# Will this change to a Trainium2 kernel pass its check?

The kernel runs 3 model parts in a row (lintf, moonenc, read2) on the 8 cores of one Trainium2 chip. It is written with Tile and Bass and kept as a source tree under src/, which a build step joins into one file. The check builds it, runs it in the instruction-level simulator with the race detector on, and compares the outputs with a reference. The source before the change passes.

## The change

~~~diff
--- a/src/moonenc/config.py
+++ b/src/moonenc/config.py
@@ -8,5 +8,5 @@
 ROW = 64
 PE_A, AC_A, DV_A, PO_A = 5, 5, 12, 1
 PE_B, AC_B, DV_B = 4, 1, 5
-PE_C, AC_C, DV_C, PO_C = 8, 5, 9, 1
+PE_C, AC_C, DV_C, PO_C = 9, 6, 9, 1
 
--- a/src/moonenc/mlp.py
+++ b/src/moonenc/mlp.py
@@ -12,39 +12,46 @@
     pe0, dv0 = l * C.PE_C, l * C.DV_C
     pe.wait_ge(T.land_mix[l], 16)
     x = M.mixA[:].rearrange("p s e -> p (s e)").rearrange("p (c b) -> p b c", b=4)
-    out = banks.half(K.pairs, 0)
-    mm.turn(pe, K.c.ident, [(out[: C.KP, b * C.OWN : (b + 1) * C.OWN], x[:, b, :]) for b in range(4)]).then_inc(T.peC, 1)
-    dve.wait_ge(T.peC, pe0 + 1)
-    dve.tensor_copy(M.mT[:].rearrange("p b t -> p (b t)"), out[: C.KP, : 4 * C.OWN]).then_inc(T.dvC, 1)
+    for n in range(2):
+        out = banks.half(K.pairs, 7 * n)
+        mm.turn(pe, K.c.ident, [(out[: C.KP, b * C.OWN : (b + 1) * C.OWN], x[:, 2 * n + b, :]) for b in range(2)]).then_inc(T.peC, 1)
+    for n, engine in enumerate((dve, K.act)):
+        src, dst = banks.half(K.pairs, 7 * n)[: C.KP, : 2 * C.OWN], M.mT[:, 2 * n : 2 * n + 2, :].rearrange("p b t -> p (b t)")
+        engine.wait_ge(T.peC, pe0 + n + 1)
+        if n == 0:
+            dve.tensor_copy(dst, src).then_inc(T.dvC, 1)
+        else:
+            K.act.activation(dst, src, AF.Copy).then_inc(T.acC, 1)
     wait_load(K, f"wo{l}")
     warm.spin(pe, K.c.ident, banks.bank(K.pairs, 6), 2)
     pe.wait_ge(T.dvC, dv0 + 1)
+    pe.wait_ge(T.acC, l * C.AC_C + 1)
     acc = banks.bank(K.pairs, 1)[: C.OWN, : C.D]
     mm.chain(pe, acc, [(M.mT[:, b, :], M.w["o"][:, b, :]) for b in range(C.KB)]).then_inc(T.peC, 1)
-    dve.wait_ge(T.peC, pe0 + 2)
+    dve.wait_ge(T.peC, pe0 + 3)
     dve.tensor_tensor(M.x[:], acc, M.x0 if l == 0 else M.x[:], OP.add).then_inc(T.dvC, 1)
     dve.wait_ge(T.dvC, dv0 + 2)
     meanwhile()
     normed.rows(K, M.x[:], T.dvC, T.poC, l * C.PO_C, dv0 + 2)
-    normed.turned(K, M.hM, C.GAIN + 2 * l + 1, 1, T.peC, T.acC, T.dvC, pe0 + 2, l * C.AC_C, dv0 + 2)
+    normed.turned(K, M.hM, C.GAIN + 2 * l + 1, 1, T.peC, T.acC, T.dvC, pe0 + 3, l * C.AC_C + 1, dv0 + 2)
 def hidden(K, l):
     pe, act, M, T = K.pe, K.act, K.m, K.mm
     wait_load(K, f"up{l}")
     wait_load(K, f"b_up{l}")
     warm.spin(pe, K.c.ident, banks.bank(K.pairs, 6), 2)
-    pe.wait_ge(T.dvC, l * C.DV_C + 8)
-    pe.wait_ge(T.acC, l * C.AC_C + 2)
     m = 0
     for g, count in enumerate(C.UP):
         acc = banks.bank(K.pairs, 4 + g)
         for n in range(count):
-            pairs = []
-            for b in range(C.KB):
+            for b in normed.ORDER:
+                if m + n == 0:
+                    normed.wait_block(K, b, T.acC, T.dvC, l * C.AC_C + 1, l * C.DV_C + 2)
                 k = C.KP + (b == C.KB - 1)
-                pairs.append((M.up[:k, b, :].rearrange("p (c m) -> p m c", m=C.HB)[:, m + n, :], M.hM[:k, b, :]))
-            last = mm.chain(pe, acc[:, n * C.OWN : (n + 1) * C.OWN], pairs)
+                w = M.up[:k, b, :].rearrange("p (c m) -> p m c", m=C.HB)[:, m + n, :]
+                out = acc[:, n * C.OWN : (n + 1) * C.OWN]
+                last = pe.matmul(out, w, M.hM[:k, b, :], start=b == 0, stop=b == 3, skip_group_check=True)
         last.then_inc(T.peC, 1)
-        act.wait_ge(T.peC, l * C.PE_C + 5 + g)
+        act.wait_ge(T.peC, l * C.PE_C + 6 + g)
         dst = M.hid[:, m : m + count, :].rearrange("p m t -> p (m t)")
         act.activation(dst, acc[:, : count * C.OWN], AF.Gelu_apprx_tanh).then_inc(T.acC, 1)
         m += count
@@ -58,10 +65,10 @@
     wait_load(K, f"dn{l}")
     m = 0
     for g, count in enumerate(C.UP):
-        pe.wait_ge(T.acC, l * C.AC_C + 3 + g)
+        pe.wait_ge(T.acC, l * C.AC_C + 4 + g)
         last = mm.chain(pe, acc, [(M.hid[:, m + n, :], M.dn[:, m + n, :]) for n in range(count)], start=False, stop=g == 2)
         m += count
     last.then_inc(T.peC, 1)
-    dve.wait_ge(T.peC, l * C.PE_C + 8)
+    dve.wait_ge(T.peC, l * C.PE_C + 9)
     dve.tensor_tensor(M.x[:] if l == 0 else M.y[:], acc, M.x[:], OP.add).then_inc(T.dvC, 1)
 
--- a/src/moonenc/normed.py
+++ b/src/moonenc/normed.py
@@ -33,4 +33,7 @@
                 K.dve.tensor_scalar(dst, src, g, None, OP.mult).then_inc(mark, 1)
             else:
                 K.act.activation(dst, src, AF.Copy, scale=g).then_inc(mark, 1)
+ORDER = (0, 2, 1, 3)
+def wait_block(K, b, ac, dv, ac0, dv0):
+    K.pe.wait_ge(dv if b < 2 else ac, dv0 + 5 + b if b < 2 else ac0 + b - 1)
 
--- a/src/moonenc/project.py
+++ b/src/moonenc/project.py
@@ -1,7 +1,8 @@
-from src.common import banks, exchange, mm
+from src.common import banks, exchange
 from src.common.names import AF, OP
 from src.common.stream import RING
 from src.moonenc import config as C
+from src.moonenc import normed
 from src.order import N
 def tables(K):
     pool, c, M = K.pool, K.c, K.mm
@@ -11,12 +12,15 @@
     pool.tensor_copy(c.turn[:, 1], c.turn_raw[:]).then_inc(M.vec, 1)
 def sums(K, l):
     pe, M, T = K.pe, K.m, K.mm
-    pe.wait_ge(T.dvA, l * C.DV_A + 6)
-    pe.wait_ge(T.acA, l * C.AC_A + 2)
     for n, name in enumerate("qkv"):
         load = N[f"m.w{name}{l}"]
         pe.wait_ge(K.ring[load % RING], 16 * (load // RING + 1))
-        mm.chain(pe, banks.bank(K.pairs, 2 + n)[: C.OWN, : C.D], [(M.hT[:, b, :], M.w[name][:, b, :]) for b in range(C.KB)]).then_inc(T.peA, 1)
+        out = banks.bank(K.pairs, 2 + n)[: C.OWN, : C.D]
+        for b in normed.ORDER:
+            if n == 0:
+                normed.wait_block(K, b, T.acA, T.dvA, l * C.AC_A, l * C.DV_A)
+            last = pe.matmul(out, M.hT[:, b, :], M.w[name][:, b, :], start=b == 0, stop=b == 3)
+        last.then_inc(T.peA, 1)
 def turn_by_position(K, l):
     act, dve, pool, M, T = K.act, K.dve, K.pool, K.m, K.mm
     pe0, ac0, dv0 = l * C.PE_A, l * C.AC_A, l * C.DV_A
--- a/src/order.py
+++ b/src/order.py
@@ -10,7 +10,7 @@
     ("lm", "land_h3", 16), ("lm", "out_h", 64), "r.tab0", "m.wq0", "m.wk0", "m.wv0",
     ("lm", "land_p3", 16), ("lm", "out_p", 64), "m.wo0", "r.tab1",
     ("mm", "land_qkv0", 16), ("mm", "out_qkv0", 16), "m.dn0", "m.wq1", "m.wk1", "m.wv1",
-    ("mm", "land_mix0", 16), ("mm", "out_mix0", 16), "r.tab2", ("mm", "peC", 2), "m.wo1", ("mm", "peC", 7), "m.up1", "m.b_up1",
+    ("mm", "land_mix0", 16), ("mm", "out_mix0", 16), "r.tab2", ("mm", "peC", 3), "m.wo1", ("mm", "peC", 8), "m.up1", "m.b_up1",
     ("mm", "land_qkv1", 16), ("mm", "out_qkv1", 16), "m.dn1", "r.tab3",
     ("mm", "land_mix1", 16), ("mm", "out_mix1", 16), "r.tab4", "r.tab5", "r.gate", "r.up", "r.wd", "r.g_m", "r.g_out",
 )
~~~

## Review

The diff splits the transposes in src/moonenc/mlp.py into two halves, at banks.half(K.pairs, 0) and banks.half(K.pairs, 7), and shifts counts on peC and acC. This look reads the whole file as it stands before the change: which waits and increments does it hold, and which banks does it write?

~~~text
$ cat -n src/moonenc/mlp.py | sed -n '1,75p'
1	from src.common import banks, mm, warm
2	from src.common.names import AF, OP, P
3	from src.common.stream import RING
4	from src.moonenc import config as C
5	from src.moonenc import normed
6	from src.order import N
7	def wait_load(K, name):
8	    n = N["m." + name]
9	    K.pe.wait_ge(K.ring[n % RING], 16 * (n // RING + 1))
10	def merge(K, l, meanwhile):
11	    pe, dve, M, T = K.pe, K.dve, K.m, K.mm
12	    pe0, dv0 = l * C.PE_C, l * C.DV_C
13	    pe.wait_ge(T.land_mix[l], 16)
14	    x = M.mixA[:].rearrange("p s e -> p (s e)").rearrange("p (c b) -> p b c", b=4)
15	    out = banks.half(K.pairs, 0)
16	    mm.turn(pe, K.c.ident, [(out[: C.KP, b * C.OWN : (b + 1) * C.OWN], x[:, b, :]) for b in range(4)]).then_inc(T.peC, 1)
17	    dve.wait_ge(T.peC, pe0 + 1)
18	    dve.tensor_copy(M.mT[:].rearrange("p b t -> p (b t)"), out[: C.KP, : 4 * C.OWN]).then_inc(T.dvC, 1)
19	    wait_load(K, f"wo{l}")
20	    warm.spin(pe, K.c.ident, banks.bank(K.pairs, 6), 2)
21	    pe.wait_ge(T.dvC, dv0 + 1)
22	    acc = banks.bank(K.pairs, 1)[: C.OWN, : C.D]
23	    mm.chain(pe, acc, [(M.mT[:, b, :], M.w["o"][:, b, :]) for b in range(C.KB)]).then_inc(T.peC, 1)
24	    dve.wait_ge(T.peC, pe0 + 2)
25	    dve.tensor_tensor(M.x[:], acc, M.x0 if l == 0 else M.x[:], OP.add).then_inc(T.dvC, 1)
26	    dve.wait_ge(T.dvC, dv0 + 2)
27	    meanwhile()
28	    normed.rows(K, M.x[:], T.dvC, T.poC, l * C.PO_C, dv0 + 2)
29	    normed.turned(K, M.hM, C.GAIN + 2 * l + 1, 1, T.peC, T.acC, T.dvC, pe0 + 2, l * C.AC_C, dv0 + 2)
30	def hidden(K, l):
31	    pe, act, M, T = K.pe, K.act, K.m, K.mm
32	    wait_load(K, f"up{l}")
33	    wait_load(K, f"b_up{l}")
34	    warm.spin(pe, K.c.ident, banks.bank(K.pairs, 6), 2)
35	    pe.wait_ge(T.dvC, l * C.DV_C + 8)
36	    pe.wait_ge(T.acC, l * C.AC_C + 2)
37	    m = 0
38	    for g, count in enumerate(C.UP):
39	        acc = banks.bank(K.pairs, 4 + g)
40	        for n in range(count):
41	            pairs = []
42	            for b in range(C.KB):
43	                k = C.KP + (b == C.KB - 1)
44	                pairs.append((M.up[:k, b, :].rearrange("p (c m) -> p m c", m=C.HB)[:, m + n, :], M.hM[:k, b, :]))
45	            last = mm.chain(pe, acc[:, n * C.OWN : (n + 1) * C.OWN], pairs)
46	        last.then_inc(T.peC, 1)
47	        act.wait_ge(T.peC, l * C.PE_C + 5 + g)
48	        dst = M.hid[:, m : m + count, :].rearrange("p m t -> p (m t)")
49	        act.activation(dst, acc[:, : count * C.OWN], AF.Gelu_apprx_tanh).then_inc(T.acC, 1)
50	        m += count
51	    act.preload_act_table(AF.Exp)
52	def second(K, l):
53	    pe, dve, M, T = K.pe, K.dve, K.m, K.mm
54	    acc = banks.bank(K.pairs, 0)[: C.OWN, : C.D]
55	    row = slice(C.ROW, C.ROW + 1)
56	    wait_load(K, "b_dn")
57	    mm.chain(pe, acc, [(K.c.ones[row, : C.OWN], K.c.rows[row, l * C.D : (l + 1) * C.D])], stop=False)
58	    wait_load(K, f"dn{l}")
59	    m = 0
60	    for g, count in enumerate(C.UP):
61	        pe.wait_ge(T.acC, l * C.AC_C + 3 + g)
62	        last = mm.chain(pe, acc, [(M.hid[:, m + n, :], M.dn[:, m + n, :]) for n in range(count)], start=False, stop=g == 2)
63	        m += count
64	    last.then_inc(T.peC, 1)
65	    dve.wait_ge(T.peC, l * C.PE_C + 8)
66	    dve.tensor_tensor(M.x[:] if l == 0 else M.y[:], acc, M.x[:], OP.add).then_inc(T.dvC, 1)
~~~

mlp.py showed turn writing half 0 (lines 15-16), the chain into bank 1 (lines 22-23), warm.spin into bank 6 (lines 20, 34), hidden using banks 4+g and second bank 0. The wait counts for blocks of hT and hM come from normed.turned. From the diff's ORDER and wait_block: on which engine, in which order and by which increments does src/moonenc/normed.py write each block, and which banks does it use?

~~~text
$ cat -n src/moonenc/normed.py | sed -n '1,40p'
1	from src.common import banks, mm, norm
2	from src.common.names import AF, OP
3	from src.moonenc import config as C
4	def rows(K, x, dv, po, po0, dv0, meanwhile=None):
5	    dve, pool, M = K.dve, K.pool, K.m
6	    var = M.mv[:, 1:2]
7	    norm.moments(dve, M.st, x, C.D).then_inc(dv, 1)
8	    dve.wait_ge(dv, dv0 + 1)
9	    dve.bn_aggr(M.mv[:], M.st[:]).then_inc(dv, 1)
10	    dve.wait_ge(dv, dv0 + 2)
11	    dve.tensor_scalar(var, var, C.EPS, None, OP.add).then_inc(dv, 1)
12	    pool.wait_ge(dv, dv0 + 3)
13	    norm.inverse(pool, M.rstd[:], var, K.c.half[: C.OWN]).then_inc(po, 1)
14	    if meanwhile:
15	        meanwhile()
16	    dve.wait_ge(po, po0 + 1)
17	    norm.center(dve, M.xh[:], x, M.mv[:, 0:1], M.rstd[:]).then_inc(dv, 1)
18	def turned(K, out, gain, pair, pe, ac, dv, pe0, ac0, dv0):
19	    x = K.m.xh[:].rearrange("p (c b) -> p b c", b=4)
20	    K.pe.wait_ge(dv, dv0 + 4)
21	    for n in range(2):
22	        bank = banks.half(K.pairs, 2 * pair + n)
23	        pairs = [(bank[: C.KP, b * C.OWN : (b + 1) * C.OWN], x[:, 2 * n + b, :]) for b in range(2)]
24	        mm.turn(K.pe, K.c.ident, pairs).then_inc(pe, 1)
25	    for n, engine, mark in ((0, K.dve, dv), (1, K.act, ac)):
26	        bank = banks.half(K.pairs, 2 * pair + n)
27	        engine.wait_ge(pe, pe0 + n + 1)
28	        for b in range(2):
29	            src, dst = bank[: C.KP, b * C.OWN : (b + 1) * C.OWN], out[: C.KP, 2 * n + b, :]
30	            at = gain + 4 * (2 * n + b)
31	            g = K.c.cols[: C.KP, at : at + 1]
32	            if n == 0:
33	                K.dve.tensor_scalar(dst, src, g, None, OP.mult).then_inc(mark, 1)
34	            else:
35	                K.act.activation(dst, src, AF.Copy, scale=g).then_inc(mark, 1)
~~~

mlp.py lines 15 and 22 place banks through banks.half and banks.bank, and the diff adds half 7 of K.pairs. This look lists bank and half selections in src/: who else writes or reads half 7 and half 0?

~~~text
$ grep -rnE 'banks\.|def (half|bank)|warm\.spin' src
src/schedule.py:23:    K.pairs, K.ring, K.c = banks.place(nc), stream.ring(tc), Consts(nc)
src/common/banks.py:4:def bank(pairs, k):
src/common/banks.py:6:def half(pairs, k):
src/moonenc/mlp.py:15:    out = banks.half(K.pairs, 0)
src/moonenc/mlp.py:20:    warm.spin(pe, K.c.ident, banks.bank(K.pairs, 6), 2)
src/moonenc/mlp.py:22:    acc = banks.bank(K.pairs, 1)[: C.OWN, : C.D]
src/moonenc/mlp.py:34:    warm.spin(pe, K.c.ident, banks.bank(K.pairs, 6), 2)
src/moonenc/mlp.py:39:        acc = banks.bank(K.pairs, 4 + g)
src/moonenc/mlp.py:54:    acc = banks.bank(K.pairs, 0)[: C.OWN, : C.D]
src/moonenc/project.py:19:        mm.chain(pe, banks.bank(K.pairs, 2 + n)[: C.OWN, : C.D], [(M.hT[:, b, :], M.w[name][:, b, :]) for b in range(C.KB)]).then_inc(T.peA, 1)
src/moonenc/project.py:27:    v = banks.bank(K.pairs, 4)[: C.OWN, : C.D].rearrange("p (h e) -> p h e", e=C.E)
src/moonenc/normed.py:22:        bank = banks.half(K.pairs, 2 * pair + n)
src/moonenc/normed.py:26:        bank = banks.half(K.pairs, 2 * pair + n)
src/moonenc/attend.py:8:    k0, k1, q0, q1 = (banks.half(K.pairs, n)[:52] for n in (4, 5, 7, 6))
src/moonenc/attend.py:48:    out = banks.half(K.pairs, 4 + i % 2)
src/moonenc/attend.py:52:    T, src, dst = K.mm, banks.half(K.pairs, 4 + i % 2)[:, :768], K.m.pT[:, i % 2].rearrange("p t q -> p (t q)")
src/moonenc/attend.py:66:    out = banks.bank(K.pairs, 6)[:, i * 52 : (i + 1) * 52]
src/moonenc/attend.py:74:    out = banks.bank(K.pairs, 6)[:, :312].rearrange("p (i e) -> p i e", e=52)
src/moonenc/attend.py:80:        warm.spin(K.pe, K.c.ident, banks.bank(K.pairs, 7), count)
src/moonenc/program.py:16:        warm.spin(K.pe, K.c.ident, banks.bank(K.pairs, bank), count)
src/read2/readout.py:7:    a, b = (banks.half(K.pairs, n) for n in (2, 3))
src/read2/readout.py:52:    out = banks.half(K.pairs, 4 + g % 2)
src/read2/mlp.py:37:    turned = [banks.half(K.pairs, n)[: C.KP, :384] for n in range(2)]
src/read2/mlp.py:48:    acc = banks.bank(K.pairs, 2)
src/read2/mlp.py:58:    out = banks.half(K.pairs, 3)[: C.KP, :256]
src/read2/mlp.py:68:        acc = banks.bank(K.pairs, 4 + n)[:, : C.HALF]
src/read2/fill.py:15:        out = banks.half(K.pairs, C.FILL[u][0])
src/read2/fill.py:27:        src = banks.half(K.pairs, C.FILL[u][0])
src/read2/program.py:6:        warm.spin(K.pe, K.c.ident, banks.bank(K.pairs, 3), count)
src/read2/combine.py:23:    out = banks.bank(K.pairs, 2)[:, : C.OWN]
src/read2/combine.py:33:        acc = banks.bank(K.pairs, n)[: C.OWN, : C.HALF]
src/lintf/norm1.py:10:    psum = banks.half(K.pairs, 3)
src/lintf/norm1.py:50:            out = banks.half(K.pairs, b)[:, :768].rearrange("p (j i c) -> p j i c", j=2, i=3)
src/lintf/norm1.py:55:    src = banks.half(K.pairs, j // 2)[:, (j % 2) * C.HALF : (j % 2 + 1) * C.HALF]
src/lintf/mix.py:7:    out = banks.half(K.pairs, 4)
src/lintf/mix.py:15:                out = banks.bank(K.pairs, b + h)[:, at : at + P]
src/lintf/mix.py:24:        src = banks.bank(K.pairs, n)[:, : tiles * P].rearrange("p (i t) -> p i t", t=P)
src/lintf/mix.py:31:    act.activation(L.ktok[:].rearrange("p c e -> p (c e)"), banks.half(K.pairs, 4)[:, : 5 * P], AF.Copy).then_inc(M.ac2, 1)
src/lintf/mix.py:36:            out = banks.bank(K.pairs, bank)[:, (s - slots[0]) * 130 : (s - slots[0] + 1) * 130]
src/lintf/mix.py:40:        src = banks.bank(K.pairs, bank)[:, : len(slots) * 130].rearrange("p (s e) -> p s e", e=130)
(62 lines in all)
~~~

normed.turned gives blocks 0 and 1 to dve (dv0+5, dv0+6) and 2 and 3 to act (ac0+1, ac0+2), as lines 7-35 show. Forty of the 62 bank lines are printed: attend.py lines 8 and 80 also use half or bank 7. From src/moonenc/program.py line 16 in that list: in what order are the stages called, and which banks does warm.spin write around merge and hidden?

~~~text
$ cat -n src/moonenc/program.py | sed -n '1,65p'
1	from src.common import banks, warm
2	from src.lintf import config as LC
3	from src.lintf import late
4	from src.moonenc import attend, mlp, normed, project
5	from src.moonenc import config as C
6	from src.read2 import fill
7	from src.read2.config import WINDOWS
8	def prepare(K):
9	    K.pool.memset(K.m.hM[96:, 3, :], 1.0).then_inc(K.mm.vec, 1)
10	    for n, t in enumerate((K.m.qT, K.m.kT)):
11	        K.pool.wait_ge(K.mm.vec, 3 + n)
12	        K.pool.memset(t[:], 0.0).then_inc(K.mm.vec, 1)
13	def run(K):
14	    M, T = K.m, K.mm
15	    def spin(bank, count):
16	        warm.spin(K.pe, K.c.ident, banks.bank(K.pairs, bank), count)
17	    for n, sends in (("ready", 1), ("mix", 1), ("h", 4), ("p", 4)):
18	        K.pool.wait_ge(getattr(K.lm, "out_" + n), 16 * sends)
19	    K.pool.sem_inc(T.vec, 1)
20	    for e in (K.pe, K.act, K.dve):
21	        e.wait_ge(T.vec, 6)
22	    fill.wait_all(K, K.pe, WINDOWS[0].stop)
23	    for l in range(2):
24	        K.dve.wait_ge(K.lm.y if l == 0 else T.dvC, 1 if l == 0 else C.DV_C)
25	        normed.rows(K, M.x0 if l == 0 else M.x[:], T.dvA, T.poA, l * C.PO_A, l * C.DV_A)
26	        if l == 0:
27	            late.window(K, LC.LATE_WINDOWS[0])
28	            spin(4, 2)
29	        else:
30	            fill.window(K, WINDOWS[1])
31	            spin(4, 4)
32	        normed.turned(K, M.hT, C.GAIN + 2 * l, 0, T.peA, T.acA, T.dvA, l * C.PE_A, l * C.AC_A, l * C.DV_A)
33	        spin(4, 2)
34	        project.sums(K, l)
35	        project.turn_by_position(K, l)
36	        if l == 0:
37	            late.window(K, LC.LATE_WINDOWS[1])
38	            spin(0, 6)
39	            late.send(K, 0)
40	            late.wait_all(K, K.pe, LC.LATE_WINDOWS[1].stop)
41	        else:
42	            fill.window(K, WINDOWS[2])
43	            spin(0, 6)
44	            fill.wait_all(K, K.pe, WINDOWS[2].stop)
45	        attend.run(K, l)
46	        if l == 0:
47	            late.window(K, LC.LATE_WINDOWS[2])
48	            spin(0, 3)
49	            mlp.merge(K, l, lambda: (late.window(K, LC.LATE_WINDOWS[3]), spin(0, 6)))
50	            late.send(K, 1)
51	            late.wait_all(K, K.pe, 12)
52	        else:
53	            late.total(K, 1)
54	            spin(0, 3)
55	            mlp.merge(K, l, lambda: (fill.window(K, WINDOWS[3]), spin(0, 5), K.pe.wait_ge(K.lm.y, 3)))
56	            fill.wait_all(K, K.pe, WINDOWS[3].stop)
57	        mlp.hidden(K, l)
58	        mlp.second(K, l)
~~~

program.py lines 47-57 put late.window(K, LC.LATE_WINDOWS[2]) before merge at layer 0, with late.wait_all after it at line 51, and hold fill.window at layer 1. merge now writes half 7. Line 3 imports late from src/lintf: from what do the windows' work items take their banks there, and what does wait_all do with its unit count?

~~~text
$ cat -n src/lintf/late.py | sed -n '1,60p'
1	from src.common import banks, exchange, gaps, mm
2	from src.common.names import AF, OP, P
3	from src.lintf import config as C
4	def columns(n):
5	    return slice(C.NEXT + C.LATE_N * n, C.NEXT + C.LATE_N * (n + 1))
6	def window(K, units):
7	    pe, act, dve, L, M = K.pe, K.act, K.dve, K.l, K.lm
8	    for u in units:
9	        i, at = u // 2, columns(u % 2)
10	        gaps.wait_bank(pe, M.bd, M.ba, C.LATE, u)
11	        acc = banks.bank(K.pairs, C.LATE[u][0])[:, : C.LATE_N]
12	        mm.chain(pe, acc, [(L.hid[:, m, i * P : (i + 1) * P], L.wd[:, m, at]) for m in range(4)]).then_inc(M.bp, 1)
13	        if C.LATE[u][1] == "dve":
14	            dve.wait_ge(M.bp, u + 1)
15	            dve.tensor_copy(L.part[:, i, at], acc).then_inc(M.bd, 1)
16	        else:
17	            act.wait_ge(M.bp, u + 1)
18	            act.activation(L.part[:, i, at], acc, AF.Copy).then_inc(M.ba, 1)
19	def send(K, half):
20	    pool, L, M = K.pool, K.l, K.lm
21	    pool.wait_ge(K.mm.land_qkv0, 16)
22	    gaps.wait_all(pool, M.bd, M.ba, C.LATE, 6 * half + 6)
23	    tiles, at = slice(3 * half, 3 * half + 3), slice(C.NEXT, C.D)
24	    mark = M.land_b1 if half else M.land_b0
25	    exchange.scatter(pool, L.got[:, tiles, at], L.part[:, tiles, at], mark, M.out_b, "R (S r) i c -> S (R r) i c", r=16)
26	def total(K, pair):
27	    pe, dve, L, M, c = K.pe, K.dve, K.l, K.lm, K.c
28	    pe.wait_ge(M.land_b0, 16)
29	    pe.wait_ge(M.land_b1, 16)
30	    row = slice(C.ROW_D, C.ROW_D + 1)
31	    for n in range(2):
32	        at = columns(n)
33	        pairs = [(c.ones[row, :96], c.rows[row, at])] + [(c.pick[:, 80 - 16 * i : 176 - 16 * i], L.got[:, i, at]) for i in range(6)]
34	        acc = banks.bank(K.pairs, 2 * pair + n)[:96, : C.LATE_N]
35	        mm.chain(pe, acc, pairs).then_inc(M.bs, 1)
36	        dve.wait_ge(M.bs, n + 1)
37	        dve.tensor_tensor(L.y[:, at], acc, L.x2[:, at], OP.add).then_inc(M.y, 1)
38	def wait_all(K, engine, units):
39	    gaps.wait_all(engine, K.lm.bd, K.lm.ba, C.LATE, units)
~~~

late.py line 11 takes each unit's bank from C.LATE[u][0] and line 10 guards it with gaps.wait_bank; wait_all passes its unit count to gaps. From that table in src/lintf/config.py: which banks and which draining engines do units of LATE_WINDOWS[2] and [3] have, so that half 7 of the new merge can be checked against them?

~~~text
$ cat -n src/lintf/config.py | sed -n '1,40p'
1	D, TILES, KB, EPS = 1024, 6, 8, 1e-5
2	HALF = 384
3	OWN = 96
4	PIECES = ((0, 1), (1, 1), (2, 2), (4, 2))
5	SENDS = ((0, 2), (2, 2), (4, 1), (5, 1))
6	NEXT, LATE_N = 416, 304
7	LATE = ((5, "act"), (7, "act"), (6, "act"), (5, "act"), (7, "dve"), (6, "act"), (5, "dve"), (7, "dve"), (4, "act"), (5, "dve"), (7, "act"), (6, "act"))
8	LATE_WINDOWS = (range(0, 3), range(3, 7), range(7, 10), range(10, 12))
9	G_A, B_A, G_M, B_M = ([4 * j + v for j in range(8)] for v in range(4))
10	B_UP = 48
11	VEC, VEC_UP = 0, 64
12	ROW_O, ROW_D, ROW_QK = 0, 32, 96
~~~

config.py lines 7-8 give window 2 units 7, 8 and 9 (bank 7 dve, bank 4 act, bank 5 dve) and window 3 units 10 and 11 (banks 7 and 6, both act). late.py lines 10, 22 and 39 defer the waits to gaps, and the banks mapping has yet to be read. What do the bodies in src/common/gaps.py define for wait_bank and wait_all?

~~~text
$ grep -rnE . src/common/gaps.py
1:def moved(table, u):
2:    engine = table[u][1]
3:    return engine, sum(e == engine for _, e in table[: u + 1])
4:def wait_out(engine, dve_mark, act_mark, table, u):
5:    by, count = moved(table, u)
6:    engine.wait_ge(dve_mark if by == "dve" else act_mark, count)
7:def wait_all(engine, dve_mark, act_mark, table, units):
8:    for by, mark in (("dve", dve_mark), ("act", act_mark)):
9:        engine.wait_ge(mark, sum(e == by for _, e in table[:units]))
10:def wait_bank(engine, dve_mark, act_mark, table, u):
11:    before = [w for w in range(u) if table[w][0] == table[u][0]]
12:    if before:
13:        wait_out(engine, dve_mark, act_mark, table, before[-1])
~~~

gaps.py lines 10-13 wait for the previous unit on the same bank: unit 7's drain (dve count 3, from units 4, 6 and 7) is awaited by unit 10, while unit 9 awaits unit 6 (dve count 2). Late.py line 11 uses bank and the diff uses half. Do bank(K.pairs, 7) and half(K.pairs, 7) in src/common/banks.py name the same bytes?

~~~text
$ grep -rnE . src/common/banks.py
1:from src.common.names import BF, F32, P
2:def place(nc):
3:    return [nc.alloc_psum_tensor(f"pair{k}", [P, 2, 512], F32) for k in range(4)]
4:def bank(pairs, k):
5:    return pairs[k // 2][:, k % 2, :]
6:def half(pairs, k):
7:    return pairs[k // 2][:, k % 2, :].bitcast(BF)
~~~

banks.py lines 4-7 give bank 7 and half 7 the same bytes of pair 3, so the new turn overwrites unit 7's accumulator. merge's land_mix wait at mlp.py line 13 stands before it. From attend.run in program.py line 45: who sends land_mix, after what, and does pe wait there on a dve increment that follows unit 7's copy?

~~~text
$ cat -n src/moonenc/attend.py | sed -n '44,110p'
44	    if i >= 2:
45	        a, d = moved(l, i - 2)
46	        pe.wait_ge(T.eva, a)
47	        pe.wait_ge(T.evd, d)
48	    out = banks.half(K.pairs, 4 + i % 2)
49	    pr = K.m.pr[:, i % 2, :]
50	    mm.turn(pe, K.c.ident, [(out[:, t * P : (t + 1) * P], pr[:, t * P : (t + 1) * P]) for t in range(6)]).then_inc(T.tn, 1)
51	def out_of_psum(K, l, i):
52	    T, src, dst = K.mm, banks.half(K.pairs, 4 + i % 2)[:, :768], K.m.pT[:, i % 2].rearrange("p t q -> p (t q)")
53	    engine = K.act if i in C.ON_ACT else K.dve
54	    engine.wait_ge(T.tn, 6 * l + i + 1)
55	    if i >= 2:
56	        engine.wait_ge(T.va, 6 * l + i - 1)
57	    if i in C.ON_ACT:
58	        K.act.activation(dst, src, AF.Copy).then_inc(T.eva, 1)
59	    else:
60	        K.dve.tensor_copy(dst, src).then_inc(T.evd, 1)
61	def values(K, l, i):
62	    pe, M, T = K.pe, K.m, K.mm
63	    a, d = moved(l, i)
64	    pe.wait_ge(T.eva, a)
65	    pe.wait_ge(T.evd, d)
66	    out = banks.bank(K.pairs, 6)[:, i * 52 : (i + 1) * 52]
67	    mm.chain(pe, out, [(M.pT[:, i % 2, t, :], M.qkvA[:, t, 104:156]) for t in range(6)]).then_inc(T.va, 1)
68	def divided(K, l):
69	    dve, pool, M, T = K.dve, K.pool, K.m, K.mm
70	    dve.wait_ge(T.ex, 6 * l + 6)
71	    dve.reciprocal(M.rs[:], M.rs[:]).then_inc(T.dvB, 1)
72	    dve.wait_ge(T.va, 6 * l + 6)
73	    dve.wait_ge(T.dvB, l * C.DV_B + 4)
74	    out = banks.bank(K.pairs, 6)[:, :312].rearrange("p (i e) -> p i e", e=52)
75	    dve.tensor_tensor(M.mix[:], out, M.rs[:].unsqueeze(2).to_broadcast([P, 6, 52]), OP.mult).then_inc(T.dvB, 1)
76	    pool.wait_ge(T.dvB, l * C.DV_B + 5)
77	    exchange.scatter(pool, M.mixA[:], M.mix[:], T.land_mix[l], getattr(T, f"out_mix{l}"), "R (S r) i e -> S (i r) R e", r=16)
78	def run(K, l):
79	    def spin(count):
80	        warm.spin(K.pe, K.c.ident, banks.bank(K.pairs, 7), count)
81	    heads(K, l)
82	    for i in range(2):
83	        scores(K, l, i)
84	        row_max(K, l, i)
85	    spin(3)
86	    for i in range(C.TILES):
87	        weights(K, l, i)
88	        if i and i - 1 in C.ON_ACT:
89	            out_of_psum(K, l, i - 1)
90	        if i + 2 < C.TILES:
91	            scores(K, l, i + 2)
92	            row_max(K, l, i + 2)
93	        turned(K, l, i)
94	        if i not in C.ON_ACT:
95	            out_of_psum(K, l, i)
96	        if i:
97	            values(K, l, i - 1)
98	        spin(1)
99	    values(K, l, C.TILES - 1)
100	    divided(K, l)
101	    K.act.preload_act_table(AF.Gelu_apprx_tanh)
~~~

attend.py lines 75-77 tie land_mix to dvB count 5, a dve increment issued before program.py line 47 issues unit 7's copy, so that wait leaves the copy unordered. Other counts moved too: peC to 9 and acC to 6 per layer. Which lines of src/ increment or wait on peC, acC or a count of lm bd, such that another wait would need a new number or order bank 7?

~~~text
$ grep -rnE 'peC|acC|AC_C|PE_C|\bbd\b' src
src/order.py:13:    ("mm", "land_mix0", 16), ("mm", "out_mix0", 16), "r.tab2", ("mm", "peC", 2), "m.wo1", ("mm", "peC", 7), "m.up1", "m.b_up1",
src/moonenc/config.py:11:PE_C, AC_C, DV_C, PO_C = 8, 5, 9, 1
src/moonenc/mlp.py:12:    pe0, dv0 = l * C.PE_C, l * C.DV_C
src/moonenc/mlp.py:16:    mm.turn(pe, K.c.ident, [(out[: C.KP, b * C.OWN : (b + 1) * C.OWN], x[:, b, :]) for b in range(4)]).then_inc(T.peC, 1)
src/moonenc/mlp.py:17:    dve.wait_ge(T.peC, pe0 + 1)
src/moonenc/mlp.py:23:    mm.chain(pe, acc, [(M.mT[:, b, :], M.w["o"][:, b, :]) for b in range(C.KB)]).then_inc(T.peC, 1)
src/moonenc/mlp.py:24:    dve.wait_ge(T.peC, pe0 + 2)
src/moonenc/mlp.py:29:    normed.turned(K, M.hM, C.GAIN + 2 * l + 1, 1, T.peC, T.acC, T.dvC, pe0 + 2, l * C.AC_C, dv0 + 2)
src/moonenc/mlp.py:36:    pe.wait_ge(T.acC, l * C.AC_C + 2)
src/moonenc/mlp.py:46:        last.then_inc(T.peC, 1)
src/moonenc/mlp.py:47:        act.wait_ge(T.peC, l * C.PE_C + 5 + g)
src/moonenc/mlp.py:49:        act.activation(dst, acc[:, : count * C.OWN], AF.Gelu_apprx_tanh).then_inc(T.acC, 1)
src/moonenc/mlp.py:61:        pe.wait_ge(T.acC, l * C.AC_C + 3 + g)
src/moonenc/mlp.py:64:    last.then_inc(T.peC, 1)
src/moonenc/mlp.py:65:    dve.wait_ge(T.peC, l * C.PE_C + 8)
src/moonenc/plan.py:35:NAMES = ("peA", "acA", "dvA", "poA", "peB", "acB", "dvB", "sc", "mx", "ex", "tn", "evd", "eva", "va", "peC", "acC", "dvC", "poC", "vec")
src/read2/plan.py:51:NAMES = ("pe", "ac", "dv", "po", "fp", "fd", "fa", "sc", "mx", "ex", "tn", "ev", "va", "acc", "peC", "acC", "dvC", "sent")
src/read2/combine.py:11:    act.activation(R.cf[:], minus, AF.Exp, scale=-1.0, bias=least).then_inc(T.acC, 1)
src/read2/combine.py:12:    dve.wait_ge(T.acC, 1)
src/read2/combine.py:24:    mm.chain(pe, out, [(R.wide[:].rearrange("p s r -> p (s r)"), one)]).then_inc(T.peC, 1)
src/read2/combine.py:25:    dve.wait_ge(T.peC, 1)
src/read2/combine.py:34:        mm.chain(pe, acc, [(R.mixer[:], R.pkA[:, at])]).then_inc(T.peC, 1)
src/read2/combine.py:36:            dve.wait_ge(T.peC, 2)
src/read2/combine.py:39:            act.wait_ge(T.peC, 3)
src/read2/combine.py:40:            act.activation(R.fin[:, at], acc, AF.Copy).then_inc(T.acC, 1)
src/read2/combine.py:42:    pool.wait_ge(T.acC, 2)
src/lintf/plan.py:43:NAMES = ("pe1", "ac1", "dv1", "po1", "pe2", "ac2", "dv2", "pe3", "ac3", "dv3", "po3", "up", "hid", "dn", "pd", "pa", "sm", "bp", "bd", "ba", "bs", "y", "ready", "out_ready", "out_mix", "out_h", "out_p", "out_b")
src/lintf/late.py:10:        gaps.wait_bank(pe, M.bd, M.ba, C.LATE, u)
src/lintf/late.py:15:            dve.tensor_copy(L.part[:, i, at], acc).then_inc(M.bd, 1)
src/lintf/late.py:22:    gaps.wait_all(pool, M.bd, M.ba, C.LATE, 6 * half + 6)
src/lintf/late.py:39:    gaps.wait_all(engine, K.lm.bd, K.lm.ba, C.LATE, units)
~~~

Beside that grep over src/, the diff changes the counts of peC and acC of mm in step. lm bd is awaited through late.py lines 10, 22 and 39; between unit 7 and merge's turn, line 10 makes pe wait for unit 9's bank, but only to count 2, short of unit 7's count 3. A second hazard: sums now writes bank 2 after its dvA wait and before its acA wait, and fill.window precedes it at program.py line 30. Which lines of src/read2 define or use WINDOWS and FILL?

~~~text
$ grep -rnE 'FILL|WINDOWS' src/read2
src/read2/config.py:6:_WINDOWS = (
src/read2/config.py:12:FILL = sum(_WINDOWS, ())
src/read2/config.py:13:_ENDS = [sum(map(len, _WINDOWS[: n + 1])) for n in range(len(_WINDOWS))]
src/read2/config.py:14:WINDOWS = [range(end - len(w), end) for w, end in zip(_WINDOWS, _ENDS)]
src/read2/fill.py:7:    gaps.wait_all(engine, K.rm.fd, K.rm.fa, C.FILL, units)
src/read2/fill.py:12:        gaps.wait_bank(pe, K.rm.fd, K.rm.fa, C.FILL, u)
src/read2/fill.py:15:        out = banks.half(K.pairs, C.FILL[u][0])
src/read2/fill.py:24:        if C.FILL[u][1] != engine:
src/read2/fill.py:27:        src = banks.half(K.pairs, C.FILL[u][0])
src/read2/program.py:3:from src.read2.config import WINDOWS
src/read2/program.py:13:    fill.window(K, WINDOWS[4])
src/read2/program.py:18:    fill.window(K, WINDOWS[5])
src/read2/program.py:22:    fill.window(K, WINDOWS[6])
~~~

The grep did not show the tuples: it pointed to src/read2/config.py lines 6-14, where FILL joins _WINDOWS. Bank 2 is written by sums before its acA wait, and half 7 by merge at layer 1. Do the units of windows 1, 2 and 3 use bank 2, 3, 4 or 7, and which engine drains each?

~~~text
$ cat -n src/read2/config.py | sed -n '1,20p'
1	D, WIDE, EXTRA, HID, OWN, EPS = 576, 416, 160, 192, 16, 1e-6
2	KB, KP = 6, 96
3	GROUPS, TILES = 6, 8
4	HALF = 288
5	SLOT = (1, 2, 3, 0, 4, 5)
6	_WINDOWS = (
7	    ((5, "act"), (6, "dve"), (5, "act"), (6, "dve")),
8	    ((5, "act"), (7, "act"), (6, "act")), ((5, "act"), (7, "dve"), (6, "dve"), (5, "act"), (7, "dve")), ((5, "act"), (7, "act"), (6, "act")),
9	    ((5, "act"), (7, "act"), (6, "act"), (4, "dve"), (5, "act"), (7, "dve"), (6, "act"), (4, "dve"), (5, "dve"), (7, "act")),
10	    ((6, "act"), (7, "dve")), ((6, "act"), (7, "dve"), (6, "dve")),
11	)
12	FILL = sum(_WINDOWS, ())
13	_ENDS = [sum(map(len, _WINDOWS[: n + 1])) for n in range(len(_WINDOWS))]
14	WINDOWS = [range(end - len(w), end) for w, end in zip(_WINDOWS, _ENDS)]
~~~

config.py lines 8-14 of read2 show banks 5, 6 and 7 for windows 1 to 3, so fill does not meet sums on banks 2 to 4. The undrained unit 7 on bank 7 at layer 0 stays without an ordering wait in the lines read. Bodies of exchange.scatter, mm.turn and the heads of attend.py were not read. Does the check report a race on pair 3 between dve and pe?

## Verdict

1. The change splits merge's transposes into half 0 (drained by dve) and half 7 (drained by act), and waits block by block in sums and hidden.
2. Before, merge wrote half 0 (mlp.py 15-16). banks.py 4-7 give half 7 and bank 7 the same bytes.
3. Main risk, layer 0: program.py 47 runs units 7, 8 and 9 (lintf/config.py 7-8). Unit 7 fills bank 7 and dve copies it (late.py 11-15). By gaps.py 10-13, unit 8 has no earlier bank 4 user and unit 9 waits for unit 6, bd count 2. Unit 7 is count 3, first awaited by unit 10 inside meanwhile, after the turn.
4. merge's wait on land_mix follows dvB count 5 (attend.py 75-77), issued on dve before unit 7's copy. Nothing read makes pe wait for that copy before the turn, so the turn into half 7 races with it; the old dvC wait at mlp.py 21 came in time for unit 10. The race likely fires.
5. Counts: peC 2+1+2+3+1=9 and acC 1+2+3=6; the waits and order.py (3, 8) agree.
6. Early sums writes bank 2: windows 1 to 3 use banks 5 to 7 (read2/config.py 8). So this hazard is closed for fill. Early hidden: program.py lines 51 and 56 wait for all late units and for the fill units through window 3.
7. Unit 10 against act's half 7 copy: pe waits acC before the chain.
8. Open, weighed small: mm.turn and exchange bodies were not read.

Forecast: data race.

## The check

~~~text
tile_stack_lintf_moonenc_read2.py: 41 modules, 1676 lines
E   concourse.bass_interp.WorkerRaceCondition: Worker process crashed during simulation: 1 (exit code 1), 3 (exit code 1), 4 (exit code 1), 5 (exit code 1), 6 (exit code 1), 7 (exit code 1), 8 (exit code 1)
E   Worker 1 raised bass_rust.PsumBankConflict: PSUM bank conflict (core 0): PE WRITE(pair3) and the earlier DVE READ(pair3) both use PSUM bank 7, partitions 0-31, and nothing orders them: the earlier instruction is DVE instruction #100 and engine PE is only synchronized with DVE instructions through #99. Two engines may not access one 2048-byte PSUM bank within the same 32-partition quadrant at the same time, reads included and whether or not their bytes overlap (here partitions 0-127 on DVE and 0-103 on PE): the bank is one single-ported RAM per partition and the hardware does not arbitrate. On trn2 the NEFF runs to completion and NRT reports TRAINIUM_NC_ERROR_TYPE_PSUM_COLLISION (NRT_EXEC_COMPLETED_WITH_ERR, code 1004), a colliding read can return corrupted data and a colliding Activation or DVE write is mostly dropped; measured for every pairing of a PE write, an Activation read or write and a DVE read or write in one block, clean across quadrants and across banks. Order the two with a semaphore wait, or put them on different banks. (neuron-cc's scheduler fences such pairs, in a 
E   Prior Instruction I-1540 : DVE TensorCopy wait:S[l_bp]>=8 out=[dt.bfloat16@timed_kernel/l_part_117_set+3792:[[6144, 128], [1, 304]]] in=[dt.float32@pair3_set+512:[[1024, 128], [1, 304]]]  update:S[l_bd]++1 layer=timed_kernel
E   Current Instruction I-1560 :  PE Matmult out=[dt.bfloat16@pair3_set+1024:[[2048, 104], [1, 96]]] in=[dt.bfloat16@timed_kernel/c_ident_94_set:[[128, 96], [1, 96]], dt.bfloat16@timed_kernel/m_mixA_145_set+2:[[416, 96], [4, 104]]] start_tensor_calc=True stop_tensor_calc=True is_transpose=True tile_size=(128, 128) tile_position=(0, 0)  layer=timed_kernel
E   Prior READ AP: PhysicalAccessPattern(ap=[[1024, 128], [1, 304]], offset=512, dtype=dt.float32, dynamic_ap_info=None, memref='pair3', memsetref='pair3_set', shape_register=None, bass_ap=None)
E   Current WRITE AP: PhysicalAccessPattern(ap=[[2048, 104], [1, 96]], offset=1024, dtype=dt.bfloat16, dynamic_ap_info=None, memref='pair3', memsetref='pair3_set', shape_register=None, bass_ap=None)
E   Prior Instruction Traceback:
E     File "test_sim_stack_lintf_moonenc_read2.py", line 1161, in test_tile_stack_lintf_moonenc_read2
E       _rtest()
E     File "test_sim_stack_lintf_moonenc_read2.py", line 867, in test_tile_stack_lintf_moonenc_read2
E       _ret = tile_stack_lintf_moonenc_read2_kernel(tc, ins, outs)
E     File "src/main.py:12, in tile_stack_lintf_moonenc_read2_kernel
E       schedule__run(tc, ins, outs)
E     File "src/schedule.py:62, in schedule__run
E       moonenc_program__run(K)
E     File "src/moonenc/program.py:47, in moonenc_program__run
E       lintf_late__window(K, lintf_config__LATE_WINDOWS[2])
E     File "src/lintf/late.py:15, in lintf_late__window
E       dve.tensor_copy(L.part[:, i, at], acc).then_inc(M.bd, 1)
E   Current Instruction Traceback:
E     File "test_sim_stack_lintf_moonenc_read2.py", line 1161, in test_tile_stack_lintf_moonenc_read2
E       _rtest()
E     File "test_sim_stack_lintf_moonenc_read2.py", line 867, in test_tile_stack_lintf_moonenc_read2
E       _ret = tile_stack_lintf_moonenc_read2_kernel(tc, ins, outs)
E     File "src/main.py:12, in tile_stack_lintf_moonenc_read2_kernel
E       schedule__run(tc, ins, outs)
E     File "src/schedule.py:62, in schedule__run
E       moonenc_program__run(K)
E     File "src/moonenc/program.py:49, in moonenc_program__run
E       moonenc_mlp__merge(K, l, lambda: (lintf_late__window(K, lintf_config__LATE_WINDOWS[3]), spin(0, 6)))
E     File "src/moonenc/mlp.py:17, in moonenc_mlp__merge
E       common_mm__turn(pe, K.c.ident, [(out[: moonenc_config__KP, b * moonenc_config__OWN : (b + 1) * moonenc_config__OWN], x[:, 2 * n + b, :]) for b in range(2)]).then_inc(T.peC, 1)
E     File "src/common/mm.py:9, in common_mm__turn
E       last = pe.transpose(out, src, ident[:rows, :rows])
E   (The other workers' errors are in this exception's `raised`, and on stderr.)
1 failed
~~~

## Finding the cause

The output gives PE's transpose into bank 7 against unit 7's DVE TensorCopy, unordered, as traced. One possible cure keeps the split and takes a bank that is drained at both layers; mlp.py uses bank 1 only after both copies are awaited. Which lines of src/ use K.pairs without banks, such as attend.py's scores, or call late.total, so as to touch bank 1?

~~~text
$ grep -rnE 'pairs\[|K\.pairs\b[^,]|pairs = |late\.total|total\(K' src
src/schedule.py:51:    both = [K.c.ident, K.r.h2A, K.r.tab, K.r.tabT, K.r.tab4, *K.pairs]
src/schedule.py:52:    return [t[:] for t in found + K.pairs], [t[:] for t in own + both if t is not K.r.finA]
src/common/mm.py:2:    pairs = list(pairs)
src/common/banks.py:5:    return pairs[k // 2][:, k % 2, :]
src/common/banks.py:7:    return pairs[k // 2][:, k % 2, :].bitcast(BF)
src/moonenc/project.py:27:    qk = K.pairs[1][: C.OWN, :, : C.D].rearrange("p t (h e) -> p t h e", e=C.E)
src/moonenc/normed.py:23:        pairs = [(bank[: C.KP, b * C.OWN : (b + 1) * C.OWN], x[:, 2 * n + b, :]) for b in range(2)]
src/moonenc/attend.py:10:        pairs = [(out[:, n * P : (n + 1) * P], x[:, i, cols]) for n, i in enumerate(tiles)]
src/moonenc/attend.py:28:        out = K.pairs[i % 2][:, n, :384]
src/moonenc/attend.py:33:    softmax.minus_max(K.dve, K.m.nm[:, i : i + 1], K.pairs[i % 2][:, :, :384]).then_inc(K.mm.mx, 1)
src/moonenc/attend.py:40:    softmax.exps(act, pr, K.pairs[i % 2][:, :, :384], M.nm[:, i : i + 1], M.rs[:, i : i + 1]).then_inc(T.ex, 1)
src/moonenc/program.py:53:            late.total(K, 1)
src/read2/readout.py:23:    out = [K.pairs[g % 2][:, n, :] for n in range(2)]
src/read2/readout.py:34:    softmax.minus_max(dve, out[:, g : g + 1], K.pairs[g % 2][:]).then_inc(T.mx, 1)
src/read2/readout.py:44:    softmax.exps(act, pr, K.pairs[g % 2][:], R.nm[:, g : g + 1], R.gs[:, g : g + 1]).then_inc(T.ex, 1)
src/read2/readout.py:63:    out, total, final = K.pairs[3][:, :, : C.HALF], R.stat[:, 1:2], g == C.GROUPS - 1
src/read2/readout.py:65:        pairs = [(R.pT[:, g % 2, v, :], R.tab[:, g * C.TILES + v, n * C.HALF : (n + 1) * C.HALF]) for v in range(C.TILES)]
src/read2/mlp.py:80:    R, z = K.r, K.pairs[0][: C.OWN, :, : C.HALF]
src/read2/mlp.py:85:def total(K):
src/read2/mlp.py:87:    z = K.pairs[0][: C.OWN, :, : C.HALF]
src/read2/fill.py:17:            pairs = [(out[:, t * P : (t + 1) * P], R.tab[:, g * C.TILES + t, b * P : (b + 1) * P]) for t in range(C.TILES)]
src/read2/fill.py:19:            pairs = [(out[64 * (t // 4) : 64 * (t // 4) + 64, (t % 4) * P : (t % 4 + 1) * P], R.tab[:, g * C.TILES + t, 512:]) for t in range(C.TILES)]
src/read2/program.py:21:    mlp.total(K)
src/lintf/mlp.py:60:def total(K, p):
src/lintf/mlp.py:65:    pairs = [(K.c.pick[:, 80 - 16 * i : 176 - 16 * i], L.got[:, i, : C.NEXT]) for i in range(i0, i0 + n)]
src/lintf/merge.py:14:        pairs = [(c.ident[:96, :96], L.xo[:, at]), (c.ones[0:1, :96], c.rows[C.ROW_O : C.ROW_O + 1, at])]
src/lintf/late.py:26:def total(K, pair):
src/lintf/late.py:33:        pairs = [(c.ones[row, :96], c.rows[row, at])] + [(c.pick[:, 80 - 16 * i : 176 - 16 * i], L.got[:, i, at]) for i in range(6)]
src/lintf/program.py:70:    mlp.total(K, 0)
src/lintf/program.py:74:        mlp.total(K, p)
~~~

The grep shows pair i % 2 in attend.py lines 28-40 (scores, row_max and weights), and program.py line 53 as a late.total call at pair 1, which means banks 2 and 3, not 1. Bank 1 thus rests on the readers in attend.py. From lines 20 to 48: how is pe ordered after the last minus_max and exps of pair 0 before merge begins?

~~~text
$ cat -n src/moonenc/attend.py | sed -n '1,50p'
1	from src.common import banks, exchange, mm, softmax, warm
2	from src.common.names import AF, OP, P
3	from src.moonenc import config as C
4	def heads(K, l):
5	    pe, act, dve, M, T = K.pe, K.act, K.dve, K.m, K.mm
6	    x, pe0 = M.qkvA, l * C.PE_B
7	    pe.wait_ge(T.land_qkv[l], 16)
8	    k0, k1, q0, q1 = (banks.half(K.pairs, n)[:52] for n in (4, 5, 7, 6))
9	    for out, tiles, cols in ((k0, range(3), slice(52, 104)), (k1, range(3, 6), slice(52, 104)), (q0, range(1), slice(0, 52)), (q1, range(1, 6), slice(0, 52))):
10	        pairs = [(out[:, n * P : (n + 1) * P], x[:, i, cols]) for n, i in enumerate(tiles)]
11	        mm.turn(pe, K.c.ident, pairs).then_inc(T.peB, 1)
12	    act.wait_ge(T.peB, pe0 + 2)
13	    act.activation(M.kT[:52, 384:], k1[:, :384], AF.Copy).then_inc(T.acB, 1)
14	    for n, (dst, src) in enumerate(((M.kT[:52, :384], k0[:, :384]), (M.qT[:52, :P], q0[:, :P]), (M.qT[:52, P:], q1[:, : 5 * P]))):
15	        dve.wait_ge(T.peB, pe0 + (1, 3, 4)[n])
16	        dve.tensor_copy(dst, src).then_inc(T.dvB, 1)
17	def moved(l, i):
18	    on_act = sum(t <= i for t in C.ON_ACT)
19	    return l * len(C.ON_ACT) + on_act, l * (6 - len(C.ON_ACT)) + i + 1 - on_act
20	def scores(K, l, i):
21	    pe, M, T = K.pe, K.m, K.mm
22	    if i < 2:
23	        pe.wait_ge(T.dvB, l * C.DV_B + 2 + i)
24	        pe.wait_ge(T.acB, l * C.AC_B + 1)
25	    if i >= 2:
26	        pe.wait_ge(T.ex, 6 * l + i - 1)
27	    for n in range(2):
28	        out = K.pairs[i % 2][:, n, :384]
29	        last = pe.matmul(out, M.qT[:, i * P : (i + 1) * P], M.kT[:, n * 384 : (n + 1) * 384], start=True, stop=True)
30	    last.then_inc(T.sc, 1)
31	def row_max(K, l, i):
32	    K.dve.wait_ge(K.mm.sc, 6 * l + i + 1)
33	    softmax.minus_max(K.dve, K.m.nm[:, i : i + 1], K.pairs[i % 2][:, :, :384]).then_inc(K.mm.mx, 1)
34	def weights(K, l, i):
35	    act, M, T = K.act, K.m, K.mm
36	    act.wait_ge(T.mx, 6 * l + i + 1)
37	    if i >= 2:
38	        act.wait_ge(T.tn, 6 * l + i - 1)
39	    pr = M.pr[:, i % 2, :].rearrange("p (n k) -> p n k", n=2)
40	    softmax.exps(act, pr, K.pairs[i % 2][:, :, :384], M.nm[:, i : i + 1], M.rs[:, i : i + 1]).then_inc(T.ex, 1)
41	def turned(K, l, i):
42	    pe, T = K.pe, K.mm
43	    pe.wait_ge(T.ex, 6 * l + i + 1)
44	    if i >= 2:
45	        a, d = moved(l, i - 2)
46	        pe.wait_ge(T.eva, a)
47	        pe.wait_ge(T.evd, d)
48	    out = banks.half(K.pairs, 4 + i % 2)
49	    pr = K.m.pr[:, i % 2, :]
50	    mm.turn(pe, K.c.ident, [(out[:, t * P : (t + 1) * P], pr[:, t * P : (t + 1) * P]) for t in range(6)]).then_inc(T.tn, 1)
~~~

attend.py shows the last pair 0 read is tile 4: act waits mx, and pe waits ex for tiles 4 and 5 at line 43, so bank 1 is drained before merge. Another loosened wait remains: sums writes bank 2 at layer 0 before acA. Which lines of src/lintf/mlp.py write and read bank 2 last, and on which engine?

~~~text
$ grep -rnE 'banks\.(bank|half)\(|act\.activation\(|then_inc\(M\.y' src/lintf/mlp.py
17:        acc = banks.bank(K.pairs, 4 + g % 3)
28:            act.activation(L.hid[:, m, i * P : (i + n) * P], src, AF.Gelu_apprx_tanh, bias=c[:, C.B_UP + m : C.B_UP + m + 1]).then_inc(M.hid, 1)
38:    acc = banks.bank(K.pairs, DOWN[i % 3])[:, : C.NEXT]
45:        act.activation(L.part[:, i, : C.NEXT], acc, AF.Copy).then_inc(M.pa, 1)
59:    mm.chain(pe, banks.bank(K.pairs, 2)[:96, : C.NEXT], [(c.ones[row, :96], c.rows[row, : C.NEXT])], stop=False)
66:    m = mm.chain(pe, banks.bank(K.pairs, 2)[:96, : C.NEXT], pairs, start=False, stop=last)
73:    dve.tensor_tensor(L.y[:, : C.NEXT], banks.bank(K.pairs, 2)[:96, : C.NEXT], L.x2[:, : C.NEXT], OP.add).then_inc(M.y, 1)
~~~

lintf/mlp.py lines 59-73 show bank 2 last written by pe and then read by dve for M.y, and dve order puts that read before the dvA counts that sums awaits. The cure puts the second half on bank 1, which attend.py lines 26-43 drain before merge. Does the check pass with the second half there?

The message names a PSUM bank conflict on pair3, bank 7: PE's Matmult transpose from src/moonenc/mlp.py line 17 writes it while the DVE TensorCopy of late.py line 15, waiting for bp 8 (unit 7), may still read it. program.py line 47 issues units 7, 8 and 9. PE awaits unit 6 for unit 9 (bd 2), and unit 7's bd 3 only at unit 10, later in meanwhile. The land_mix wait follows dvB count 5, which dve issued before the copy. The changed line with banks.half(K.pairs, 7 * n) set it off. Bank 1 is clear: pe waits on ex at attend.py line 43, and the chain into bank 1 in merge follows the waits for both copies.

~~~diff
--- a/src/moonenc/mlp.py
+++ b/src/moonenc/mlp.py
@@ -13,10 +13,10 @@
     pe.wait_ge(T.land_mix[l], 16)
     x = M.mixA[:].rearrange("p s e -> p (s e)").rearrange("p (c b) -> p b c", b=4)
     for n in range(2):
-        out = banks.half(K.pairs, 7 * n)
+        out = banks.half(K.pairs, n)
         mm.turn(pe, K.c.ident, [(out[: C.KP, b * C.OWN : (b + 1) * C.OWN], x[:, 2 * n + b, :]) for b in range(2)]).then_inc(T.peC, 1)
     for n, engine in enumerate((dve, K.act)):
-        src, dst = banks.half(K.pairs, 7 * n)[: C.KP, : 2 * C.OWN], M.mT[:, 2 * n : 2 * n + 2, :].rearrange("p b t -> p (b t)")
+        src, dst = banks.half(K.pairs, n)[: C.KP, : 2 * C.OWN], M.mT[:, 2 * n : 2 * n + 2, :].rearrange("p b t -> p (b t)")
         engine.wait_ge(T.peC, pe0 + n + 1)
         if n == 0:
             dve.tensor_copy(dst, src).then_inc(T.dvC, 1)
~~~

The check likely passes: the two transposes stay split between dve and act, now on banks 0 and 1, which attention has drained, and the chain into bank 1 waits for both copies. The remaining counts and the block order in sums and hidden agreed on the lines read.

~~~text
tile_stack_lintf_moonenc_read2.py: 41 modules, 1676 lines
Relative error of output 0 in the simulator: 3.094e-03
Relative error of output 1 in the simulator: 3.559e-03
Relative error of output 2 in the simulator: 8.780e-03
1 passed
~~~

The fix was run again with one part left out at a time (lines of the changed kernel):
- src/moonenc/mlp.py:16: needed; without it: E   concourse.bass_interp.WorkerRaceCondition: Worker process crashed during simulation: 2 (exit code 1), 3 (exit code 1), 4 (exit code 1), 6 (exit code 1), 7 (exit code 1), 8 (exit code 1)
- src/moonenc/mlp.py:19: needed; without it: E   concourse.bass_interp.WorkerRaceCondition: Worker process crashed during simulation: 1 (exit code 1), 3 (exit code 1), 6 (exit code 1), 7 (exit code 1)

## Why

In src/moonenc/mlp.py the changed merge transposes its second half into bank 7 of pair3. At layer 0, program.py line 47 has already issued late unit 7, whose accumulator DVE copies out of that bank (late.py line 15). PE's waits reach bd 2 for unit 9; bd 3, which marks unit 7's copy, is awaited at unit 10, after the transpose. The land_mix wait stems from dvB, incremented before that copy. The failing run named this pair of instructions; with write and read moved to bank 1, the check passed. Leaving out either edit splits writer and reader across banks, so those failures do not isolate the mechanism.

In these runs, PE's merge transposes held on banks whose last reads PE's earlier waits covered, and failed on bank 7, where those waits stopped short of DVE's copy.

Read before the verdict: src/moonenc/mlp.py:1-75, src/moonenc/normed.py:1-40, src/moonenc/program.py:1-65, src/lintf/late.py:1-60, src/lintf/config.py:1-40, src/moonenc/attend.py:44-110, src/read2/config.py:1-20.
